# Will this change to a Trainium2 kernel pass its check?

The kernel runs 3 model parts in a row (gemma, jetmoe, whisper) on the 8 cores of one Trainium2 chip. It is written with Tile and Bass and kept as a source tree under src/, which a build step joins into one file. The check builds it, runs it in the instruction-level simulator with the race detector on, and compares the outputs with a reference. The source before the change passes.

## The change

~~~diff
--- a/src/whisper/mlp.py
+++ b/src/whisper/mlp.py
@@ -20,7 +20,7 @@
     turn(nc, [pt[:, m, :] for m in range(2)], [k.x2f[:, m, :] for m in range(2)], k.const.ident32)
     k.res3 = k.tile("work", "res3", [T, CW], F32)
     nc.vector.tensor_copy(k.res3[:].rearrange("t (q m) -> t m q", m=2), pt[:])
-def mlp(k, beside):
+def mlp(k):
     nc = k.nc
     ups = [k.bank("up", [P, T], turn=m) for m in range(NM)]
     dn = [k.bank("down", [P, n, T], turn=b) for b, n in enumerate((5, 3, 2))]
@@ -58,7 +58,6 @@
     var = variance(nc, st, EPS)
     rstd = k.tile("work", "ln3_rstd", [T, 1], F32)[:]
     rsqrt_by_power(nc, rstd, var, k.const)
-    beside()
     rest_of_mean()
     spread(0)
     up(2)
@@ -107,10 +106,7 @@
     nc = k.nc
     ps = k.bank("reduce", [T, CW])
     for j in range(NK):
-        last = nc.tensor.matmul(
-            ps[:, j::NK], lhsT=k.Y3[:, T * j : T * j + T], rhs=k.every16[:], start=True, stop=True
-        )
-    k.mark["reduce"] = last
+        nc.tensor.matmul(ps[:, j::NK], lhsT=k.Y3[:, T * j : T * j + T], rhs=k.every16[:], start=True, stop=True)
     k.yc = k.tile("work", "yc", [T, CW])
     nc.vector.tensor_tensor(out=k.yc[:], in0=ps[:], in1=k.res3[:], op=ALU.add)
 def gather_output(k):
--- a/src/whisper/order.py
+++ b/src/whisper/order.py
@@ -174,18 +174,18 @@
     for name in ("add2", "add_ahead"):
         others[name]()
     k.background.settle()
+    drip(k, 4)
+    assert not k.drips
     co_projection(k, lambda: warm(2, 3))
     fold_up(k, (3, 4))
-    drip(k, 2)
     final_residual(k)
+    k.background.loads += stores()
     warm(4, 6)
-    mlp(k, lambda: drip(k, 2))
-    assert not k.drips
+    mlp(k)
+    k.background.load_rest(k.mark["up"])
     exchange_partials(k)
-    k.background.loads += stores()
     k.ex.settle()
     warm(6, 5)
     reduce_columns(k)
-    k.background.load_rest(k.mark["reduce"])
     gather_output(k)
 
~~~

## Review

The diff moves the drip calls, the stores() loads and load_rest inside src/whisper/order.py, and drops the mark "reduce" from src/whisper/mlp.py. This first look is at the hunk's surroundings in order.py: what do drip, stores and the background loads do, and what stands before and after the moved calls?

~~~text
$ cat -n src/whisper/order.py | sed -n '115,192p'
115	def value(k, f):
116	    k.background.run("V%d0 V%d1" % (f, f))
117	    k.background.settle()
118	    swap_v(k, f, f + 1)
119	def cross_attention(k):
120	    bg, run, others = k.background, k.background.run, k.others
121	    bg.settle()
122	    swap_k(k, 4, 6)
123	    for name in ("send2", "send_rest"):
124	        others[name]()
125	    load_late(k, [k.X1, k.ST1])
126	    load_down(k)
127	    cross_q_products(k)
128	    spread_cq(k)
129	    cross_q(k)
130	    swap_cq(k)
131	    others["done"]()
132	    load_co(k)
133	    cross_q_tiles(k)
134	    bg.settle()
135	    k.kv_banks[:] = KV_BANKS_BESIDE_SCORES
136	    k.res2 = residual(k, k.x1f, 5, 2, "res2", more=6)
137	    cross_scores(k, 0)
138	    others["add0"]()
139	    run("V00")
140	    cross_softmax(k, 0)
141	    others["add1"]()
142	    run("V01 V10")
143	    cross_qc_tile(k)
144	    cross_scores(k, 1)
145	    run("V11")
146	    bg.settle()
147	    swap_v(k, 0, 2)
148	    drip(k)
149	    value(k, 2)
150	    drip(k)
151	    cross_softmax(k, 1)
152	    k.nc.scalar.preload_act_table_set("gelu_apprx_tanh_and_others")
153	    value(k, 3)
154	    drip(k)
155	    value(k, 4)
156	    cross_norm(k, 0)
157	    value(k, 5)
158	def cross_mixing(k):
159	    for g in range(2):
160	        for j in range(2):
161	            cross_transpose(k, j, g)
162	    keep_warm(k, 1, 6)
163	    cross_mix(k, [(g, f) for g in range(2) for f in range(4)] + [(0, 4), (1, 4)])
164	    cross_norm(k, 1)
165	    cross_spread(k)
166	    keep_warm(k, 1, 6)
167	    cross_mix(k, [(0, 5), (1, 5)], last=True)
168	    cross_out(k)
169	    gather_cmix(k)
170	    drip(k, 3)
171	def cross_output(k, stores):
172	    warm, others = partial(keep_warm, k), k.others
173	    fold_up(k, (0, 1, 2))
174	    for name in ("add2", "add_ahead"):
175	        others[name]()
176	    k.background.settle()
177	    co_projection(k, lambda: warm(2, 3))
178	    fold_up(k, (3, 4))
179	    drip(k, 2)
180	    final_residual(k)
181	    warm(4, 6)
182	    mlp(k, lambda: drip(k, 2))
183	    assert not k.drips
184	    exchange_partials(k)
185	    k.background.loads += stores()
186	    k.ex.settle()
187	    warm(6, 5)
188	    reduce_columns(k)
189	    k.background.load_rest(k.mark["reduce"])
190	    gather_output(k)
~~~

Those lines show where the calls stand (drip at 148, 150, 154, 170, 179 and 182; stores() at 185 between exchange_partials and k.ex.settle; load_rest at 189), but not what they do. Following the names from the diff, where in src/ are drip, drips, load_rest, stores, loads and the marks "up" and "reduce" defined and used?

~~~text
$ grep -rnE 'drip|load_rest|stores|\.loads|\.mark\b|cross_output|class Background|def settle|add_ahead' src
src/jetmoe/order.py:21:from src.jetmoe.loads import keep_own_rows, load_routed, load_shared, load_shared_down, load_small
src/jetmoe/order.py:146:    def add_ahead():
src/jetmoe/order.py:154:    steps.update(send_rest=send_rest, send_shared=send_shared_rows, add_ahead=add_ahead, done=k.ex.settle)
src/whisper/mlp.py:41:        k.mark.setdefault("up", last)
src/whisper/mlp.py:98:            summed.append(s.mark(last, 0, [k.hid, k.w_down[-1], *dn] if b == 2 else ()))
src/whisper/mlp.py:102:            s.mark(copy(nc, engine, k.y3[:, lo:hi, :], dn[b][:]), n, [k.y3, dn[b]])
src/whisper/mlp.py:113:    k.mark["reduce"] = last
src/whisper/mlp.py:119:    unordered(k.tc, own, k.mark["cleared"], "ordered through rstd")
src/whisper/order.py:17:from src.whisper.loads import load_co, load_down, load_input, load_late, load_next, load_v, own_gain
src/whisper/order.py:33:        self.mark = {}
src/whisper/order.py:35:        self.drips = []
src/whisper/order.py:36:def drip(k, n=1):
src/whisper/order.py:37:    for _ in range(min(n, len(k.drips))):
src/whisper/order.py:38:        k.drips.pop(0)()
src/whisper/order.py:148:    drip(k)
src/whisper/order.py:150:    drip(k)
src/whisper/order.py:154:    drip(k)
src/whisper/order.py:170:    drip(k, 3)
src/whisper/order.py:171:def cross_output(k, stores):
src/whisper/order.py:174:    for name in ("add2", "add_ahead"):
src/whisper/order.py:179:    drip(k, 2)
src/whisper/order.py:182:    mlp(k, lambda: drip(k, 2))
src/whisper/order.py:183:    assert not k.drips
src/whisper/order.py:185:    k.background.loads += stores()
src/whisper/order.py:189:    k.background.load_rest(k.mark["reduce"])
src/whisper/project.py:55:    k.mark.setdefault("o", first)
src/whisper/project.py:71:    k.mark[name + "s"] = k.ex.last_send
src/whisper/vectors.py:38:    k.mark["cleared"] = k.nc.gpsimd.memset(k.OUT[:], 0.0)
src/whisper/vectors.py:57:    k.mark.setdefault("columns", last)
src/whisper/self_attn.py:20:    k.mark.setdefault("x", last)
src/whisper/cross_query.py:15:    k.mark["cq"] = accumulate(k.nc, k.cq_ps[:], [(k.X1[:, a, :], k.w_cq[:, a, :]) for a in range(NK)])
src/schedule.py:21:        whisper.cross_output(w, stores=partial(jetmoe.collected, j))
src/schedule.py:57:    w.drips += jetmoe.collections(j)
src/gemma/mlp.py:36:            multiplied.append(s.mark(last, pe, read if multiplied else ()))
src/gemma/mlp.py:39:        s.wait(nc.scalar, s.mark(scaled_gate, dve, [ps["w_gate"]]))
src/gemma/mlp.py:41:        activated = s.mark(activation, act, [gate])
src/gemma/mlp.py:44:        s.wait(nc.vector, activated, s.mark(scaled_up, dve, [ps["w_up"], k.r2]))
src/gemma/mlp.py:46:        s.mark(hidden, dve, [gelu, up, h])
src/gemma/order.py:11:from src.gemma.loads import load_attention, load_columns, load_down, load_first_group, load_gate_up
src/common/stream.py:70:                section.mark(sync.nop(), self._turn(), slots)
(50 lines in all)
~~~

The grep placed drip at src/whisper/order.py:36-38, the mark at src/whisper/mlp.py:41, and the sources of stores and drips in src/schedule.py:21 and 57 (jetmoe.collected and jetmoe.collections); load_rest's definition did not print. Following add_ahead to src/jetmoe/order.py, which closures become drips and stores, and which tiles do they touch?

~~~text
$ cat -n src/jetmoe/order.py | sed -n '112,190p'
112	    sent = shared_gather_send(k)
113	    load_window_starts(k)
114	    up_start_section(k, p)
115	    for arrival in sent:
116	        k.ex.announce(arrival)
117	    up_section(k, p)
118	    k.ex.announce(send_shared(k))
119	    down_section(k, p)
120	def send_first(k):
121	    k.ahead_sent = [send_ahead(k, 0, lane=False)]
122	def fallback(k, then):
123	    with k.tc.If(k.overflows > 0, preferred_fallthrough_block=True, label="overflow"):
124	        then(*recompute_dense(k))
125	def handed(k, m, tokens):
126	    return turned_pairs(k, m, tokens)
127	def announce_ahead(k):
128	    k.ex.announce(k.ahead_sent[0])
129	def open_root(k):
130	    k.ex_root = Exchange(k.net, [k.y[:]], sends=N_GROUPS * (TB - 1) + 1, lanes=1, stream="root")
131	def others(k, background, bank):
132	    steps, rows = {}, {}
133	    def send_rest():
134	        background.settle()
135	        k.ahead_sent.append(send_ahead(k, 1, lane=True))
136	    def send(g):
137	        background.settle()
138	        rows[g] = send_rows(k, g)
139	    def send_shared_rows():
140	        rows["shared"] = shared_rows_exchange(k)
141	    def add(g):
142	        if g == 0:
143	            k.ex.announce(rows["shared"])
144	        k.ex.announce(rows[g])
145	        background.play(sum_rows(k, g, bank))
146	    def add_ahead():
147	        k.ex.announce(k.ahead_sent[1])
148	        background.play(sum_ahead(k, bank))
149	    for g in range(N_GROUPS):
150	        steps[f"turn{g}"] = lambda g=g: background.play(turn_rows(k, g, bank))
151	        steps[f"send{g}"], steps[f"add{g}"] = (lambda g=g: send(g)), (lambda g=g: add(g))
152	    steps["cut2"] = lambda: cut_last(k)
153	    steps["turn_rest"] = lambda: background.play([turn_rest(k, bank)])
154	    steps.update(send_rest=send_rest, send_shared=send_shared_rows, add_ahead=add_ahead, done=k.ex.settle)
155	    return dict(steps, open_root=lambda: open_root(k))
156	def collections(k):
157	    parts = [lambda g=g, b=b: collect(k, g, b) for g in range(N_GROUPS) for b in range(1, TB)]
158	    return [*parts, lambda: collect_ahead(k)]
159	def collected(k):
160	    k.ex_root.root_arrived([k.y[:]])
161	    look_back(k.nc, [k.y])
162	    return [lambda _, b=b: store(k, b) for b in range(TB)]
~~~

Beside the definitions in src/jetmoe, the same grep pointed to src/common/stream.py:70, where a section marks a sync nop. What are load_rest, loads, settle and run, and on which engine or queue do they issue?

~~~text
$ cat -n src/common/stream.py | sed -n '1,80p'
1	from src.common.base import P, product, ts
2	from src.common.ordering import start_after
3	SLOTS = 24
4	def whole(tile, src):
5	    return [tile], [(tile[:], src)]
6	def in_steps(tile, src, step):
7	    return [tile], [(tile[:, i : i + step], src[:, i : i + step]) for i in range(0, tile.shape[1], step)]
8	def row(ap):
9	    return ap.rearrange("(o n) -> o n", o=1)
10	def runs(ap, n):
11	    return ap.rearrange("(p k) c -> p k c", k=n)
12	def tiles_of(ap):
13	    return ap.rearrange("(n p) c -> p n c", p=128)
14	class Ring:
15	    def __init__(self, tc, slots):
16	        self.slots, self.issued = slots, 0
17	        self.fed = [tc.alloc_semaphore(f"fed{i}") for i in range(len(slots))]
18	        self.freed = tc.alloc_semaphore("freed")
19	        self.count = [0] * len(slots)
20	        self.landed, self.sent = [], []
21	    def issue(self, queue, src, shape, dmas=1, flight=None):
22	        i, n = self.issued, len(self.slots)
23	        self.issued += 1
24	        dst = self.slots[i % n][:, 0 : product(shape)]
25	        if len(shape) == 2:
26	            dst = dst.rearrange("p (a d) -> p a d", a=shape[0])
27	        if i >= n:
28	            queue.wait_ge(self.freed, i - n + 1)
29	        for part in range(dmas):
30	            if flight is not None and len(self.sent) >= flight:
31	                queue.wait_ge(*self.sent[-flight])
32	            at = ts(part, shape[0] // dmas)
33	            queue.dma_start(out=dst[:, at], in_=src[:, at]).then_inc(self.fed[i % n], 16)
34	            self.count[i % n] += 16
35	            self.sent.append((self.fed[i % n], self.count[i % n]))
36	        self.landed.append(self.sent[-1])
37	    def take(self, engine, i):
38	        engine.wait_ge(*self.landed[i])
39	        return self.slots[i % len(self.slots)]
40	    def next(self, n):
41	        return self.holding(self.issued, self.issued + n - 1)
42	    def holding(self, first, last):
43	        return [self.slots[i % len(self.slots)] for i in range(first, min(last + 1, first + len(self.slots)))]
44	class Reader:
45	    def __init__(self, ring, engine, signals, first, pieces, per_piece):
46	        self.ring, self.engine, self.signals, self.first = ring, engine, signals, first
47	        self.per_piece, self.left, self.taken = per_piece, [per_piece] * pieces, 0
48	    def block(self, n):
49	        piece, at = divmod(n, self.per_piece)
50	        while self.taken <= piece:
51	            self.ring.take(self.engine, self.first + self.taken)
52	            self.taken += 1
53	        slots = self.ring.slots
54	        return slots[(self.first + piece) % len(slots)][:, ts(at, P)]
55	    def used(self, n, instruction, *sems):
56	        piece = n // self.per_piece
57	        self.left[piece] -= 1
58	        self.signals.signal(instruction, *sems, *([] if self.left[piece] else [self.ring.freed]))
59	class Stream:
60	    def __init__(self, tc, sections):
61	        self.tc, self.nc, self.sections, self.turn = tc, tc.nc, sections, 0
62	    def load(self, name, loads, after=None, flight=SLOTS, **how):
63	        sync, landed = self.nc.sync, []
64	        with self.sections.counted(name, "load", SLOTS) as section:
65	            if after is not None:
66	                start_after(self.tc, section.marker, after)
67	            fed = [(ring, pieces) for ring, pieces in loads if isinstance(ring, Ring)]
68	            slots = fed and fed[0][0].next(sum(len(pieces) for _, pieces in fed))
69	            if slots:
70	                section.mark(sync.nop(), self._turn(), slots)
71	            for tiles, pieces in loads:
72	                for piece in pieces:
73	                    if isinstance(tiles, Ring):
74	                        tiles.issue(sync, *piece, **how)
75	                        continue
76	                    if len(landed) >= flight:
77	                        section.wait(sync, landed[-flight])
78	                    load = sync.dma_start(out=piece[0], in_=piece[1])
79	                    landed.append(section.mark(load, self._turn(), tiles, by=16))
80	    def _turn(self):
~~~

src/jetmoe/order.py:156-162 shows drips are collect and collect_ahead, and stores() itself runs k.ex_root.root_arrived([k.y]) and look_back, then returns store closures; src/common/stream.py has a sync-queue Stream but not load_rest. Following root_arrived, announce and settle of the Exchange opened at line 130: which engine waits, on what count, and when is that wait emitted?

~~~text
$ cat -n src/common/exchange.py | sed -n '60,139p'
60	        pieces = [([src], [bass.Dst(dst, rid=to.rid, pnc=to.pnc, write_sem=arrived.sem)]) for dst, src in pieces]
61	        return bass.RemoteDMATransfer(dma_engine_mask=mask, pieces=pieces, alu_op=bass.HOSTGEN_ALU_COPY)
62	    def pair(self, moves):
63	        arrived, lane = self.arrivals.pop(0), self._lane()
64	        share = EVERY_ENGINE // len(moves(0))
65	        for arm, rank in self.peers.arms():
66	            transfers = []
67	            for n, (flip, pieces) in enumerate(moves(rank % 2)):
68	                to, mask = self.peers.reach(arm, rank ^ flip)
69	                mine = sum(1 << e for e in range(n * share, (n + 1) * share))
70	                assert mask & mine == mine, (arm.logical, mask)
71	                transfers.append(self._transfer(to, mine, pieces, arrived))
72	            self.cc.remote_dma_fused(transfers, local_sem=lane)
73	        every = [piece for parity in range(2) for _, pieces in moves(parity) for piece in pieces]
74	        self._sent(lane, EVERY_ENGINE, [src for _, src in every])
75	        self.announce((arrived, EVERY_ENGINE, [dst for dst, _ in every]))
76	    def route(self, moves, engines, buffers, lane=True):
77	        arrived, lane = self.arrivals.pop(0), self._lane(lane)
78	        how = {} if lane is None else {"local_sem": lane}
79	        for arm, rank in self.peers.arms():
80	            free, transfers = (1 << EVERY_ENGINE) - 1, []
81	            routes = [(*self.peers.reach(arm, receiver), receiver, pieces) for receiver, pieces in moves(rank)]
82	            for to, mask, receiver, pieces in sorted(routes, key=lambda r: r[1].bit_count()):
83	                mine = [e for e in range(EVERY_ENGINE) if mask & free & 1 << e][: engines[rank, receiver]]
84	                assert len(mine) == engines[rank, receiver], (arm.logical, receiver)
85	                mine = sum(1 << e for e in mine)
86	                free &= ~mine
87	                transfers.append(self._transfer(to, mine, pieces, arrived))
88	            self.cc.remote_dma_fused(transfers, **how)
89	        (total,) = {sum(n for (r, _), n in engines.items() if r == rank) for rank in range(N_CORES)}
90	        assert {sum(n for (_, r), n in engines.items() if r == rank) for rank in range(N_CORES)} == {total}
91	        self._sent(lane, total, [src for rank in range(N_CORES) for _, pieces in moves(rank) for _, src in pieces])
92	        return arrived, total, buffers
93	    def root(self, pieces, buffers, lane=True, own=False, wait=True):
94	        arrived, lane = self.arrivals.pop(0), self._lane(lane)
95	        if lane is not None:
96	            self.to_root.append((lane, [src for _, src in pieces(0)]))
97	        for arm, rank in self.peers.arms():
98	            to, mask = self.peers.reach(arm, 0)
99	            if rank or own:
100	                how = {} if lane is None else {"local_sem": lane}
101	                self.cc.remote_dma_fused([self._transfer(to, mask, pieces(rank), arrived)], **how)
102	            if not rank and wait:
103	                self._wait_at_root(arrived, own, mask, buffers)
104	        self._close()
105	        if not wait:
106	            self.at_root.append((arrived, own))
107	    def _wait_at_root(self, arrived, own, mask, buffers):
108	        increments = self.peers.root_increments + own * mask.bit_count()
109	        self.cc.wait_inc(arrived, increments, acquire=list(buffers))
110	    def root_arrived(self, buffers):
111	        for arm, rank in self.peers.arms():
112	            mask = self.peers.reach(arm, 0)[1]
113	            sent = [s for s, (_, own) in zip(self.to_root, self.at_root) if rank or own]
114	            for lane in {id(lane): lane for lane, _ in sent}.values():
115	                sources = [sources for other, sources in sent if other is lane]
116	                count = len(sources) * mask.bit_count()
117	                self.cc.wait_inc(lane, count, acquire_for_writing=sum(sources, []), block_collective=True)
118	            for arrived, own in () if rank else self.at_root:
119	                self._wait_at_root(arrived, own, mask, buffers)
120	        self.at_root, self.to_root = [], []
121	    def _settle_oldest(self):
122	        lane, count, sources = self.unread.pop(0)
123	        self.cc.wait_inc(lane, count, acquire_for_writing=sources, block_collective=True)
124	    def release(self, tile):
125	        while any(src.tensor.name == tile[:].tensor.name for u in self.unread for src in u[2]):
126	            self._settle_oldest()
127	    def settle(self):
128	        if self.tally and self.unread:
129	            sources = [src for u in self.unread for src in u[2]]
130	            self.unread = [(self.unread[0][0], sum(u[1] for u in self.unread), sources)]
131	        while self.unread:
132	            self._settle_oldest()
133	def sum_over_cores(tc, part, total):
134	    collective(tc, "AllReduce", ALU.add, ALL, ins=[part], outs=[total])
135	def gather_over_cores(tc, part, every):
136	    collective(tc, "AllGather", ALU.bypass, ALL, ins=[part], outs=[every])
~~~

The earlier grep was cut at 40 of 50 lines and did not show where load_rest is defined or who else touches background loads. With the names narrowed, and with collect, store and root tiles from src/jetmoe/order.py:156-162 added, where are these defined and used?

~~~text
$ grep -rnE 'load_rest|\.loads\b|def (collect|collect_ahead|store|look_back|start_after|settle|play|root_arrived)\b|ex_root|k\.y\b' src
src/jetmoe/order.py:21:from src.jetmoe.loads import keep_own_rows, load_routed, load_shared, load_shared_down, load_small
src/jetmoe/order.py:130:    k.ex_root = Exchange(k.net, [k.y[:]], sends=N_GROUPS * (TB - 1) + 1, lanes=1, stream="root")
src/jetmoe/order.py:160:    k.ex_root.root_arrived([k.y[:]])
src/jetmoe/order.py:161:    look_back(k.nc, [k.y])
src/jetmoe/ahead.py:81:def collect_ahead(k):
src/jetmoe/ahead.py:84:            (k.y[:, 0, ts(rank, FIRST)], k.ahead_out[:, 0:FIRST]),
src/jetmoe/ahead.py:85:            (k.y[:, 0, NEXT_D + rank * REST : NEXT_D + (rank + 1) * REST], k.ahead_out[:, FIRST:DSL]),
src/jetmoe/ahead.py:87:    k.ex_root.root(pieces, [k.y[:]], own=True, wait=False)
src/jetmoe/combine.py:32:def collect(k, g, b):
src/jetmoe/combine.py:35:    k.ex_root.root(
src/jetmoe/combine.py:36:        lambda rank: [(k.y[ts(rank, ROWS), b, cols], k.mine[g][ts(b - 1, ROWS), :])], [k.y[:]], own=True, wait=False
src/jetmoe/combine.py:38:def store(k, b):
src/jetmoe/combine.py:41:            k.stream.store([(k.out[ts(b, P), :], k.y[:, b, :])])
src/whisper/order.py:17:from src.whisper.loads import load_co, load_down, load_input, load_late, load_next, load_v, own_gain
src/whisper/order.py:185:    k.background.loads += stores()
src/whisper/order.py:189:    k.background.load_rest(k.mark["reduce"])
src/gemma/mlp.py:73:def store(k, t):
src/gemma/order.py:11:from src.gemma.loads import load_attention, load_columns, load_down, load_first_group, load_gate_up
src/common/stream.py:86:    def store(self, pieces, queue=None):
src/common/steps.py:9:def play(*steps):
src/common/steps.py:20:        self.copy_out, self.pending, self.loads = None, "", []
src/common/steps.py:25:            for _ in range(min(load, len(self.loads))):
src/common/steps.py:26:                self.loads.pop(0)(self.k.last)
src/common/steps.py:27:    def play(self, units, name=""):
src/common/steps.py:32:    def settle(self):
src/common/steps.py:36:    def load_rest(self, instruction):
src/common/steps.py:37:        while self.loads:
src/common/steps.py:38:            self.loads.pop(0)(instruction)
src/common/exchange.py:110:    def root_arrived(self, buffers):
src/common/exchange.py:127:    def settle(self):
src/common/ordering.py:3:def start_after(tc, what, instruction):
src/common/ordering.py:7:def look_back(nc, tiles):
~~~

root_arrived (src/common/exchange.py:110-120) emits waits on the lane for all arms with block_collective, plus _wait_at_root on arm rank 0, at the moment stores() is called, so stores() now puts these waits ahead of the MLP. The grep pointed to collect and store in src/jetmoe/combine.py: which sources do the drips send, and does store use its instruction argument?

~~~text
$ cat -n src/jetmoe/combine.py | sed -n '1,45p'
1	from src.common.base import BF16, P, SP, ts
2	from src.common.evacuate import copy
3	from src.common.matmul import accumulate, turn
4	from src.jetmoe.config import GROUPS, ROWS, TB
5	def turn_rows(k, g, bank):
6	    _, n = GROUPS[g]
7	    def unit(u):
8	        def products():
9	            ps = k.bank(bank(), [P, n, P], BF16)
10	            blocks = [k.yw[g][:, a, u].rearrange("p s r -> p (s r)") for a in range(n)]
11	            k.last = turn(k.nc, [ps[:, a, :] for a in range(n)], blocks, k.const.ident)
12	            rows = k.y_send[g][:, u, :].rearrange("p (n c) -> p n c", c=P)
13	            return lambda: copy(k.nc, "scalar" if u else "vector", rows, ps[:])
14	        return products
15	    return [unit(u) for u in range(2)]
16	def send_rows(k, g):
17	    pattern = "R (S r) u f -> S (R r) u f"
18	    return k.ex.scatter(k.y_recv[g][:], k.y_send[g][:], pattern, announce=False)
19	def sum_rows(k, g, bank):
20	    first, n = GROUPS[g]
21	    n_units = 1 if n <= 4 else 2
22	    def unit(i):
23	        def products():
24	            cols = ts(i, n * P // n_units)
25	            sx = k.sx[0 : k.pair.shape[0], :][:, first * P + cols.start : first * P + cols.stop]
26	            ps = k.bank(bank(), [k.pair.shape[1], cols.stop - cols.start])
27	            pairs = [(k.pair[:], sx)] + [(k.weigh[:, u, :], k.y_recv[g][:, u, cols]) for u in range(2)]
28	            k.last = accumulate(k.nc, ps[:], pairs)
29	            return lambda: copy(k.nc, "scalar" if i else "vector", k.mine[g][:, cols], ps[:])
30	        return products
31	    return [unit(i) for i in range(n_units)]
32	def collect(k, g, b):
33	    first, n = GROUPS[g]
34	    cols = slice(first * P, (first + n) * P)
35	    k.ex_root.root(
36	        lambda rank: [(k.y[ts(rank, ROWS), b, cols], k.mine[g][ts(b - 1, ROWS), :])], [k.y[:]], own=True, wait=False
37	    )
38	def store(k, b):
39	    for _, rank in k.net.peers.arms([SP]):
40	        if not rank:
41	            k.stream.store([(k.out[ts(b, P), :], k.y[:, b, :])])
~~~

The first grep pointed to src/whisper/mlp.py for the mark "up" at line 41; exchange_partials is called at src/whisper/order.py:184. Which instruction is the mark "up", and what does mlp, exchange_partials and gather_output issue on the queues that root_arrived and the stores now precede?

~~~text
$ cat -n src/whisper/mlp.py | sed -n '23,102p'
23	def mlp(k, beside):
24	    nc = k.nc
25	    ups = [k.bank("up", [P, T], turn=m) for m in range(NM)]
26	    dn = [k.bank("down", [P, n, T], turn=b) for b, n in enumerate((5, 3, 2))]
27	    bc = k.tile("work", "ln3_bc", [P, 2, T], F32)
28	    dg = k.tile("work", "ln3_dg", [T, 2, 2, T])
29	    k.hid = k.tile("work", "hid", [P, NM, T])
30	    pre = k.tile("work", "pre", [P, NM, T], F32)
31	    bc_ps, ident = [], k.const.ident[:T, :T]
32	    def diagonals(c, col, engine):
33	        scaled(nc, engine, dg[:, c, 0, :], ident, col)
34	        return lambda: diagonal_rest(nc, dg[:, c, 1, :], ident, col, dg[:, c, 0, :])
35	    def spread(c):
36	        bc_ps.append(spread_diagonals(k, "ln3", [dg[:, c, n, :] for n in range(2)], k.const.ones[:T, :]))
37	    def spread_copy(c):
38	        copy(nc, "scalar", bc[:, c, :], bc_ps[c][:])
39	    def up(m):
40	        last = accumulate(nc, ups[m][:], [(k.w_up[:, a, m::NM], k.X2[:, a, :]) for a in range(NK)])
41	        k.mark.setdefault("up", last)
42	    def center(m):
43	        nc.vector.scalar_tensor_tensor(
44	            out=pre[:, m, :], in0=bc[:, 0, :], scalar=k.upGB[:, m, 0:1], in1=ups[m][:], op0=ALU.mult,
45	            op1=ALU.add,
46	        )
47	    def gelu(m):
48	        eng = nc.gpsimd if m % 2 else nc.vector
49	        eng.tensor_tensor(out=pre[:, m, :], in0=pre[:, m, :], in1=bc[:, 1, :], op=ALU.mult)
50	        nc.scalar.activation(
51	            out=k.hid[:, m, :], in_=pre[:, m, :], func=ACTF.Gelu_apprx_tanh, bias=k.upGB[:, m, 1:2], scale=1.0
52	        )
53	    up(0)
54	    up(1)
55	    st = k.tile("work", "ln3_tot", [T, 4], F32)
56	    nmean = shared_moments(nc, st, k.ST2[:])
57	    rest_of_mean = diagonals(0, nmean, "scalar")
58	    var = variance(nc, st, EPS)
59	    rstd = k.tile("work", "ln3_rstd", [T, 1], F32)[:]
60	    rsqrt_by_power(nc, rstd, var, k.const)
61	    beside()
62	    rest_of_mean()
63	    spread(0)
64	    up(2)
65	    diagonals(1, rstd, "vector")()
66	    spread_copy(0)
67	    center(0)
68	    spread(1)
69	    spread_copy(1)
70	    up(3)
71	    center(1)
72	    gelu(0)
73	    up(4)
74	    gelu(1)
75	    for m in (2, 3, 4):
76	        center(m)
77	        gelu(m)
78	    down(k, dn)
79	def down(k, dn):
80	    nc = k.nc
81	    k.y3 = k.tile("work", "y3", [P, NK, T])
82	    parts = ((0, 5), (5, 8), (8, 10))
83	    def add(m, b, j):
84	        lo = parts[b][0]
85	        return nc.tensor.matmul(
86	            dn[b][:, j - lo, :], lhsT=k.w_down[m][:, j::NK], rhs=k.hid[:, m, :], start=m == 0 and j == lo,
87	            stop=m == NM - 1, skip_group_check=True,
88	        )
89	    for m in range(NM - 1):
90	        for b, part in enumerate(parts):
91	            for j in range(*part):
92	                add(m, b, j)
93	    with k.sections.counted("partial_sums", "step", 3) as s:
94	        summed = []
95	        for b, part in enumerate(parts):
96	            for j in range(*part):
97	                last = add(NM - 1, b, j)
98	            summed.append(s.mark(last, 0, [k.hid, k.w_down[-1], *dn] if b == 2 else ()))
99	        for b, (lo, hi) in enumerate(parts):
100	            n, engine = (2, "scalar") if b == 1 else (1, "vector")
101	            s.wait(getattr(nc, engine), summed[b])
102	            s.mark(copy(nc, engine, k.y3[:, lo:hi, :], dn[b][:]), n, [k.y3, dn[b]])
~~~

The grep pointed to src/common/steps.py:20-38 for loads, play, settle and load_rest, all on the background object. Which loads wait in the list when stores() is added, and can a play or settle in the moved stretch pop them?

~~~text
$ cat -n src/common/steps.py | sed -n '1,45p'
1	def run(steps, count=None):
2	    while count is None or count > 0:
3	        try:
4	            next(steps)
5	        except StopIteration:
6	            return
7	        if count is not None:
8	            count -= 1
9	def play(*steps):
10	    for step in steps:
11	        if callable(step):
12	            step()
13	        elif isinstance(step, tuple):
14	            run(*step)
15	        else:
16	            run(step)
17	class Background:
18	    def __init__(self, k, units, conflicts):
19	        self.k, self.units, self.conflicts = k, units, conflicts
20	        self.copy_out, self.pending, self.loads = None, "", []
21	    def run(self, names, load=1):
22	        for name in names.split():
23	            assert not (self.pending and self.conflicts(self.pending, name)), (self.pending, name)
24	            self.play([self.units.pop(name)], name)
25	            for _ in range(min(load, len(self.loads))):
26	                self.loads.pop(0)(self.k.last)
27	    def play(self, units, name=""):
28	        for unit in units:
29	            copy_out = unit()
30	            self.settle()
31	            self.copy_out, self.pending = copy_out, name
32	    def settle(self):
33	        if self.copy_out:
34	            self.copy_out()
35	        self.copy_out, self.pending = None, ""
36	    def load_rest(self, instruction):
37	        while self.loads:
38	            self.loads.pop(0)(instruction)
~~~

steps.py:36-38 with combine.py:38-41 and order.py:162 shows that store ignores its instruction, so the mark "up" orders nothing. Hazards now open: y, mine and ahead_out bytes, the root lane count, a blocked collective queue, a sync queue held by stores, a missing mark. From lines 84-87 of ahead.py and 36 of combine.py: where are these tiles placed, freed, and shared?

~~~text
$ grep -rnE '"y"|"mine|\.mine\b|ahead_out|"reduce"|\by3\b|Y3\b|"yc"|Plan\(|def (place|free|share|over)|w\.drips|open_root|root_increments' src
src/jetmoe/owners.py:20:    k.pairs = k.tile("early", "mine_total", [P, 2])
src/jetmoe/fallback.py:14:def overflow_limits(k):
src/jetmoe/fallback.py:27:def overflow_counts(k):
src/jetmoe/fallback.py:34:def overflow_sum(k, place):
src/jetmoe/fallback.py:36:def overflow_flag(k, place):
src/jetmoe/fallback.py:50:        self.mine = tile("hid", "mine", [P, E], F32)
src/jetmoe/fallback.py:80:    dve.tensor_tensor(s.mine[:], s.gates[:], k.is_mine[:], ALU.mult)
src/jetmoe/fallback.py:81:    dve.tensor_reduce(s.weight[:], s.mine[:], AX.X, ALU.add)
src/jetmoe/shared.py:5:def shared_bank(k, b):
src/jetmoe/shared.py:7:def shared_products(k, b):
src/jetmoe/shared.py:10:def shared_activate(k, b, p=None):
src/jetmoe/shared.py:30:def shared_turn(k, b, hs, p=None):
src/jetmoe/shared.py:43:def shared_gather_send(k):
src/jetmoe/shared.py:49:def shared_down_place(k):
src/jetmoe/shared.py:51:def shared_down_products(k, p, b):
src/jetmoe/shared.py:64:def shared_rows_exchange(k):
src/jetmoe/order.py:129:def open_root(k):
src/jetmoe/order.py:155:    return dict(steps, open_root=lambda: open_root(k))
src/jetmoe/plan.py:14:def place_tiles(k):
src/jetmoe/plan.py:40:    k.ahead_out = k.tile("keep", "ahead_out", [P, DSL], at=WEIGH_AT + 2 * UA * P + 2 * DSL)
src/jetmoe/plan.py:50:    k.mine = [
src/jetmoe/plan.py:51:        k.tile(region, f"mine{g}", [OWN, group_width(g)], at=at)
src/jetmoe/plan.py:52:        for g, (region, at) in enumerate((("mine0", 0), ("mine1", 0), ("x", MINE2)))
src/jetmoe/ahead.py:78:            return lambda: copy(k.nc, "scalar", k.ahead_out[:, at : at + n], ps[:])
src/jetmoe/ahead.py:84:            (k.y[:, 0, ts(rank, FIRST)], k.ahead_out[:, 0:FIRST]),
src/jetmoe/ahead.py:85:            (k.y[:, 0, NEXT_D + rank * REST : NEXT_D + (rank + 1) * REST], k.ahead_out[:, FIRST:DSL]),
src/jetmoe/combine.py:29:            return lambda: copy(k.nc, "scalar" if i else "vector", k.mine[g][:, cols], ps[:])
src/jetmoe/combine.py:36:        lambda rank: [(k.y[ts(rank, ROWS), b, cols], k.mine[g][ts(b - 1, ROWS), :])], [k.y[:]], own=True, wait=False
src/whisper/mlp.py:81:    k.y3 = k.tile("work", "y3", [P, NK, T])
src/whisper/mlp.py:102:            s.mark(copy(nc, engine, k.y3[:, lo:hi, :], dn[b][:]), n, [k.y3, dn[b]])
src/whisper/mlp.py:104:    parts = k.y3[:].rearrange("p j t -> p (j t)")
src/whisper/mlp.py:105:    k.ex.scatter(k.Y3[:], parts, "R (S s) f -> S (R s) f", sizes=dict(s=16))
src/whisper/mlp.py:108:    ps = k.bank("reduce", [T, CW])
src/whisper/mlp.py:111:            ps[:, j::NK], lhsT=k.Y3[:, T * j : T * j + T], rhs=k.every16[:], start=True, stop=True
src/whisper/mlp.py:113:    k.mark["reduce"] = last
src/whisper/mlp.py:114:    k.yc = k.tile("work", "yc", [T, CW])
src/whisper/order.py:100:    others["open_root"]()
src/whisper/order.py:189:    k.background.load_rest(k.mark["reduce"])
src/whisper/plan.py:10:        vr=[P, NF, 192], vo=[P, NF, 128], CO=[P, NC, T], CM=[64, NC, TC], X2=[P, NK, T], Y3=[P, NK * T],
src/schedule.py:57:    w.drips += jetmoe.collections(j)
(63 lines in all)
~~~

The result showed mine placed in regions "mine0", "mine1" and "x" (src/jetmoe/plan.py:50-52) and the mark "reduce" read at src/whisper/order.py:189, but was cut at 40 of 63 lines and did not show y's place. From the region argument and exchange.py:93-120: in src/common, what do regions, lanes and the root increments rest on?

~~~text
$ grep -rnE 'region|_lane\(|def (_close|_sent|_lane|announce|arms|reach|__init__|tile|place)|root_increments|wait_inc|\.cc =|arrivals =|unread\.append|def look_back|start_after\(|"reduce"|def store|store_queue' src/common
src/common/handover.py:2:    def __init__(self, tiles):
src/common/arena.py:13:    def __init__(self, sbuf, psum):
src/common/arena.py:15:    def place(self, name, shape, dtype, at):
src/common/arena.py:25:    def __init__(self, arena, layer, regions, banks):
src/common/arena.py:26:        self.arena, self.layer, self.regions, self.banks = arena, layer, regions, banks
src/common/arena.py:27:        ranges = sorted(regions.values())
src/common/arena.py:31:        self.used = dict.fromkeys(regions, 0)
src/common/arena.py:32:    def tile(self, region, name, shape, dtype=BF16, at=None):
src/common/arena.py:33:        first, size = self.regions[region]
src/common/arena.py:36:            at = self.used[region]
src/common/arena.py:37:            self.used[region] += need
src/common/arena.py:38:        assert at + need <= size, (self.layer, region, name, at, need, size)
src/common/arena.py:40:    def lay(self, owner, region, dtype=BF16, **shapes):
src/common/arena.py:43:                tiles = [self.tile(region, f"{name}{i}", shape[1], dtype) for i in range(shape[0])]
src/common/arena.py:45:                tiles = self.tile(region, name, shape, dtype)
src/common/arena.py:47:    def free(self, *regions):
src/common/arena.py:48:        for region in regions:
src/common/arena.py:49:            self.used[region] = 0
src/common/sections.py:2:    def __init__(self, tc):
src/common/sections.py:14:    def __init__(self):
src/common/sections.py:22:    def __init__(self, tc, name, sems):
src/common/peers.py:6:    def __init__(self, tc):
src/common/peers.py:14:        (self.root_increments,) = sums
src/common/peers.py:15:    def arms(self, engines=(POOL,)):
src/common/peers.py:29:    def reach(self, arm, rank):
src/common/stream.py:12:def tiles_of(ap):
src/common/stream.py:15:    def __init__(self, tc, slots):
src/common/stream.py:45:    def __init__(self, ring, engine, signals, first, pieces, per_piece):
src/common/stream.py:60:    def __init__(self, tc, sections):
src/common/stream.py:66:                start_after(self.tc, section.marker, after)
src/common/stream.py:86:    def store(self, pieces, queue=None):
src/common/stream.py:93:                start_after(self.tc, load.ins, instruction)
src/common/constants.py:25:    def __init__(self, tc, arena):
src/common/plan.py:64:    "up_gb": 4, "x2_turned": 7, "up": (0, 1, 2, 3, 4), "ln3": 6, "down": (7, 5, 0), "reduce": 4,
src/common/steps.py:18:    def __init__(self, k, units, conflicts):
src/common/matmul.py:38:def make_zeros(k, region, columns=512):
src/common/matmul.py:39:    k.zeros = k.tile(region, "zeros", [P, columns])
src/common/exchange.py:8:    def __init__(self, tc):
src/common/exchange.py:15:    def __init__(self, net, buffers, sends, lanes, stream=None, tally=False):
src/common/exchange.py:18:        self.cc = self.block.__enter__()
(58 lines in all)
~~~

src/common/peers.py:15 showed POOL as the default engine of arms, and src/common/plan.py:64 the bank table; lane definitions and y's region did not print. Following line 64 and the region argument of src/common/arena.py:33: which regions of the two layers share bytes with "x" and the mine regions, and is "work" or any MLP tile among them?

~~~text
$ cat -n src/common/plan.py | sed -n '26,105p'
26	    "early": (154496, 5248),
27	    "x": (162176, 18432),
28	    "late": (180608, 3712),
29	    "keep": (184320, 23808),
30	}
31	DENSE = {"w": (0, 24576), "hid": (121856, 5120), "x": (65728, 16384)}
32	WHISPER_LOADED = [(32768, 32960), (86208, 3904)]
33	WHISPER = {
34	    "remote": (0, 32768),
35	    "first": (32768, 57344),
36	    "memT": (90112, 15360),
37	    "late": (106496, 20480),
38	    "late2": (135168, 8064),
39	    "wide": (143232, 15744),
40	    "work": (180608, 22080),
41	    "x": (208128, 2560),
42	    "gain": (212256, 32),
43	}
44	WHISPER_EARLY = {"early": (110592, 16384)}
45	GEMMA_BANKS = {
46	    "xT": (0, 1, 6), "rot": 7, "k": 2, "v": 3, "q": (4, 5),
47	    "scores": 6, "turned": 1, "mix": 7,
48	    "gain": (2, 3), "y": (2, 3), "row_y": 1, "row_x": 1, "sum_y": 0, "sum_x": 6, "x1T": 0, "r2": 6,
49	    "w_gate": (4, 2), "w_up": (5, 3),
50	    "w_gate_piped": (0, 2, 4), "w_up_piped": (1, 3, 5),
51	    "y2": (6, 5), "row_z": (0, 0, 0, 1), "sum_z": (7, 2, 7, 0),
52	}
53	DOWN_BANKS = ((0, 3), (3, 3), (6, 3), (9, 1), (10, 3), (13, 3))
54	CUT_BANKS = ({"vector": 0, "scalar": 1}, {"vector": 2, "scalar": 3}, {"vector": 4, "scalar": 5})
55	AHEAD_BANKS = ((6, "vector"), (7, "scalar"))
56	WHISPER_BANKS = {
57	    "columns": 0, "qkv_rows": 1, "qkv_gb": (0, 1), "x_own": 6,
58	    "qk": 6, "v": 7, "qk_turned": 5, "qkc_turned": 7,
59	    "self_scores": (6, 5, 7), "self_P": 6, "self_mix": 5,
60	    "project": (5, 6), "gram": 7,
61	    "memT": (0, 1),
62	    "cq_rows": 0, "cq_gb": 5, "cq": 7, "cq_turned": 7, "cqc": 5,
63	    "scores": (0, 3), "P": (0, 1, 3, 4), "norm": 0, "mix": 2, "mix_c": 5,
64	    "up_gb": 4, "x2_turned": 7, "up": (0, 1, 2, 3, 4), "ln3": 6, "down": (7, 5, 0), "reduce": 4,
65	}
66	KV_BANKS = [2, 3, 4]
67	KV_BANKS_BESIDE_SCORES = [6, 7]
68	check_apart([JETMOE[r] for r in ("ws", "early", "late")], [GEMMA[r] for r in ("hid0", "h2", "wo")])
69	check_apart([WHISPER["x"], *WHISPER_LOADED], DENSE.values())
70	check_apart([JETMOE[r] for r in ("mine0", "mine1")], [*DENSE.values(), *(WHISPER[r] for r in WHISPER)])
71	check_apart([JETMOE[r] for r in ("x", "ws", "rows", "keep", "recv", "early", "hs_all")], DENSE.values())
72	check_apart([JETMOE["x"]], [WHISPER[r] for r in WHISPER])
73	check_apart([JETMOE[r] for r in ("x", "ws", "rows", "keep", "recv", "early")], WHISPER_EARLY.values())
74	assert GEMMA_Y == JETMOE["x"]
~~~

src/common/plan.py:27, 29 and 40 give JETMOE "x" as 162176 to 180608, "work" as 180608 to 202688, and "keep" from 184320, which overlaps "work"; line 72 checks "x" against every WHISPER region. Still open are y's region, WEIGH_AT, the lane setup before src/common/exchange.py:60 and look_back. Does the check on the changed kernel agree with a pass?

## Verdict

1. The change issues the last four root sends of k.ex_root before co_projection, and stores() with its root_arrived waits before mlp.
2. Sources: src/jetmoe/order.py:141-148 plays the sums, and settle at src/whisper/order.py:176 emits the last copy. The sends still follow it.
3. Counts: the drips are 3, 3 and 4, as many as 1+1+1+3+2+2 before, and root_arrived still follows them. src/common/exchange.py:113-116 counts the recorded sends. Lane setup was not read, so a semaphore race is open but unlikely.
4. Blocking: the lane wait (line 117) now precedes the partial scatter. Each core issues its sends before that wait, and the arrivals declared for core 0 (119) come from those same root sends. No cycle appears in these lines.
5. Mark: store ignores its instruction (src/jetmoe/order.py:162, src/jetmoe/combine.py:38-41), so "up" for "reduce" orders nothing. No reader of the mark "reduce" in src/common printed.
6. Memory: mine2 lies in "x", 162176 to 180608, and "work" starts at 180608; src/common/plan.py:70 and 72 keep mine0, mine1 and "x" apart from WHISPER. ahead_out lies in "keep", which overlaps "work"; its offset was not read, but its send now precedes the MLP tiles and acquire_for_writing comes earlier.
7. The heaviest risk is early remote writing into y, whose region did not print; it likely lies in "x". It stays open, weighed as likely safe: passes.

Forecast: passes.

## The check

~~~text
tile_stack_gemma_jetmoe_whisper.py: 53 modules, 3406 lines
Relative error of output 0 in the simulator: 7.891e-03
Relative error of output 1 in the simulator: 8.938e-03
Relative error of output 2 in the simulator: 9.927e-03
1 passed
~~~

## What the pass rests on

The check passed, so the changed kernel agrees with the verdict. The settle at src/whisper/order.py:176 now stands directly before the four root sends and emits the copy that is still pending there, if any. From src/jetmoe/ahead.py:78-87, printed in part by the earlier greps: is the last unit's copy still pending before that settle, and which bytes of ahead_out does it write?

~~~text
$ cat -n src/jetmoe/ahead.py | sed -n '50,90p'
50	    lo, hi, parts = rank * DSL, (rank + 1) * DSL, []
51	    for owner in range(N_CORES):
52	        for first, n, at in ((owner * FIRST, FIRST, 0), (NEXT_D + owner * REST, REST, FIRST)):
53	            a, b = max(lo, first), min(hi, first + n)
54	            if a < b:
55	                parts.append((owner, slice(a - first + at, b - first + at), slice(a - lo, b - lo)))
56	    return parts
57	SPLIT_ENGINES = {
58	    (0, 0): 4, (0, 1): 4, (1, 1): 2, (1, 2): 4, (1, 3): 2, (2, 3): 4, (2, 4): 4, (3, 4): 2, (3, 5): 4, (3, 6): 2,
59	    (4, 6): 4, (4, 7): 4, (5, 0): 4, (5, 1): 2, (5, 2): 2, (6, 2): 2, (6, 3): 2, (6, 4): 2, (6, 5): 2, (7, 5): 2,
60	    (7, 6): 2, (7, 7): 4,
61	}
62	def send_shared(k):
63	    def moves(rank):
64	        return [(to, [(k.s_ahead[:, there], k.s_send[:, 0, here])]) for to, there, here in split_columns(rank)]
65	    return k.ex.route(moves, SPLIT_ENGINES, [k.s_ahead[:]], lane=False)
66	def turned_pairs(k, m, tokens):
67	    ident = k.const.ident[0:tokens, 0:tokens]
68	    here = [(of[0:tokens, m:FIRST:2], ident) for of in (k.x_ahead, k.s_ahead)]
69	    return here, [(k.ahead_recv[0][:, u, m::2], k.weigh_ahead[:, u, 0:tokens]) for u in range(UA)]
70	def sum_ahead(k, bank):
71	    def unit(i):
72	        def products():
73	            at, n = (0, FIRST) if i == 0 else (FIRST, REST)
74	            ps = k.bank(bank(), [P, n])
75	            pairs = [(k.const.ident[:], of[:, at : at + n]) for of in (k.x_ahead, k.s_ahead)]
76	            pairs += [(k.weigh_ahead[:, u, :], k.ahead_recv[i][:, u, :]) for u in range(UA)]
77	            k.last = accumulate(k.nc, ps[:], pairs)
78	            return lambda: copy(k.nc, "scalar", k.ahead_out[:, at : at + n], ps[:])
79	        return products
80	    return [unit(i) for i in range(2)]
81	def collect_ahead(k):
82	    def pieces(rank):
83	        return [
84	            (k.y[:, 0, ts(rank, FIRST)], k.ahead_out[:, 0:FIRST]),
85	            (k.y[:, 0, NEXT_D + rank * REST : NEXT_D + (rank + 1) * REST], k.ahead_out[:, FIRST:DSL]),
86	        ]
87	    k.ex_root.root(pieces, [k.y[:]], own=True, wait=False)
~~~

The answer is yes: sum_ahead has two units (src/jetmoe/ahead.py:80), and play leaves the second copy, of ahead_out[:, FIRST:DSL] (line 78), pending until the next play or settle. collect_ahead sends that slice at line 85. With the settle put just behind the four sends, does the check refuse the read of that slice?

In cross_output the call k.background.settle() emits the copy of the second sum_ahead unit, on the scalar engine, into ahead_out[:, FIRST:DSL]. The changed kernel sends that slice to y right behind it, in the last of the four drips. With settle moved behind drip(k, 4), the send is issued before its source is written, so no earlier write exists for it to wait on. It should fail as a bad read of ahead_out[:, FIRST:DSL], in bytes that are unwritten or another tensor's.

~~~diff
--- a/src/whisper/order.py
+++ b/src/whisper/order.py
@@ -173,8 +173,8 @@
     fold_up(k, (0, 1, 2))
     for name in ("add2", "add_ahead"):
         others[name]()
+    drip(k, 4)
     k.background.settle()
-    drip(k, 4)
     assert not k.drips
     co_projection(k, lambda: warm(2, 3))
     fold_up(k, (3, 4))
~~~

The kernel builds, and the simulator stops with a bad read: the root send of ahead_out[:, FIRST:DSL] meets bytes reported as uninitialized or potentially conflicting with another tensor.

~~~text
tile_stack_gemma_jetmoe_whisper.py: 53 modules, 3406 lines
E   concourse.bass_interp.WorkerFailure: Worker process crashed during simulation: 2 (exit code 1), 3 (exit code 1), 4 (exit code 1), 6 (exit code 1), 7 (exit code 1), 8 (exit code 1)
E   Worker 2 raised RuntimeError: Attempt to read data for sbuf tensor jetmoe_ahead_out_3562 (id: 218) accessed memory that's potentially conflicting with
E     - gemma_rows_x_860 (debug: Some(OpDebugInfo(OpDebugInfoData { op_name: None, tensorizer_id: None, filename: Some("tile_stack_gemma_jetmoe_whisper.py"), lineno: Some(44), bass_funcname: Some("common_arena__Arena.place"), kernel_name: Some("test_tile_stack_gemma_jetmoe_whisper:timed_kernel"), 
E    [len(self.mem_ids) = 441]
E   caused by RuntimeError: in instruction I-11038: OpDebugInfo(OpDebugInfoData { op_name: None, tensorizer_id: None, filename: Some("tile_stack_gemma_jetmoe_whisper.py"), lineno: Some(341), bass_funcname: Some("common_exchange__Exchange.root"), kernel_name: Some("test_tile_stack_gemma_jetmoe_whisper:timed_kernel"), 
E   (The other workers' errors are in this exception's `raised`, and on stderr.)
1 failed
~~~

## Why

In src/whisper/order.py the changed kernel issues the last four root sends of k.ex_root directly behind k.background.settle(). That settle emits the pending copy of the second sum_ahead unit into ahead_out[:, FIRST:DSL] (src/jetmoe/ahead.py:78), and collect_ahead, the last of the four, sends that slice to y (line 85). This version passed. With settle moved behind drip(k, 4), worker 2 raised in Exchange.root: a read of jetmoe_ahead_out met memory potentially conflicting with gemma_rows_x. This bears out the copy-before-send order. The runs do not isolate the earlier stores() with its root_arrived, the earlier load_rest or the dropped mark "reduce".

The source before the change and the changed kernel both emit the pending ahead_out copy before its root send and passed; the variant that issued the send first failed.

Read before the verdict: src/whisper/order.py:115-192, src/jetmoe/order.py:112-190, src/common/stream.py:1-80, src/common/exchange.py:60-139, src/jetmoe/combine.py:1-45, src/whisper/mlp.py:23-102, src/common/steps.py:1-45, src/common/plan.py:26-105.
